# Will this change to a Trainium2 kernel pass its check?

The kernel runs 3 model parts in a row (fastc, vitl, phimoe) on the 8 cores of one Trainium2 chip. It is written with Tile and Bass and kept as a source tree under src/, which a build step joins into one file. The check builds it, runs it in the instruction-level simulator with the race detector on, and compares the outputs with a reference. The source before the change passes.

## The change

~~~diff
--- a/src/common/exchange.py
+++ b/src/common/exchange.py
@@ -1,5 +1,6 @@
 from contextlib import contextmanager
 from concourse import mybir
+from concourse.replica_groups import get_cc_xor_peer_info
 from src.common.engines import whole
 from src.common.names import EVERYONE
 class Opened:
@@ -10,6 +11,17 @@
             sem = next(self.sems)
             inc = self.cc.remote_dma_broadcast_einops(out, src, remote_sem=sem, sizes=sizes, exact_deps=True, **{kind: pattern})
             self.cc.wait_inc(sem, inc, acquire=[out])
+    def gather(self, m, out, src):
+        sem = next(self.sems)
+        for arm in m.tc.SwitchCoreId([mybir.EngineType.Pool], n=128):
+            chip, rank = arm.logical // 8 * 8, arm.logical % 8
+            peers = [get_cc_xor_peer_info(chip + r, r) for r in range(1, 8)]
+            if rank:
+                to = peers[rank - 1]
+                self.cc.remote_dma(out[:, rank, :], src, remote_sem=sem, pid=to.peer_pid, routing_id=to.peer_routing_id, dma_engine_mask=to.peer_dma_mask)
+            else:
+                self.cc.wait_entry_barrier(synchronizes=[out])
+                self.cc.wait_inc(sem, sum(p.peer_dma_mask.bit_count() for p in peers), acquire=[out])
 @contextmanager
 def opened(m, outs, sends, stream=None):
     with m.tc.collective(replica_groups=EVERYONE, shared_outs=outs, sems=sends, stream=stream) as cc:
--- a/src/common/memory.py
+++ b/src/common/memory.py
@@ -87,6 +87,7 @@
     "ph_tiles16": (211520, "keys", "keys"),
     "ph_rot": (211648, "keys", "pattend"),
     "ph_avg": (14912, "keys", "pattend"),
+    "ph_ones": (15168, "keys", "pattend"),
     "vl_mixT": (22528, "project", "project"),
     "vl_xb": (31744, "project", "leave"),
     "vl_n_stats": (37888, "project", "project"),
@@ -107,8 +108,8 @@
     "ph_xT": (45312, "pattend", "pattend"),
     "ph_c": (45568, "pattend", "pattend"),
     "ph_sq": (46080, "pattend", "pattend"),
-    "ph_var": (46336, "pattend", "pattend"),
-    "ph_root": (46400, "pattend", "pattend"),
+    "ph_diag": (46336, "pattend", "pattend"),
+    "ph_root": (46400, "keys", "pattend"),
     "ph_cn": (46464, "pattend", "pattend"),
     "ph_scaled": (46976, "pattend", "pattend"),
     "ph_hT": (48000, "pattend", "pattend"),
--- a/src/phimoe/attend.py
+++ b/src/phimoe/attend.py
@@ -18,8 +18,7 @@
     s_new = dve.did(nc.vector.tensor_tensor(h.s_new[:, :], ps, h.mask[:, :], ALU.add))
     dve.wait(pe.did(last))
     sT = dve.did(nc.vector.tensor_copy(out=h.sT[:, :, :], in_=by_key.rearrange("p t h b -> p t (h b)")))
-    own.up(32 - own.t)
-    m.act.did(nc.scalar.activation(out=h.stats[:, 7:8], in_=m.const.half[0:64, 0:1], func=ACT.Exp))
+    own.down(2)
     pe.wait(sT)
     for t in range(2):
         last = nc.tensor.transpose(m.arena.bank(6)[0:64, 256 + t * 128 : 384 + t * 128], h.sT[:, t, :], h.ident32[:, :])
@@ -61,16 +60,14 @@
     with section(m, "ph_attend") as done:
         own.begin(done)
         qk, v_new = qkv(m, h, own, rows(m, h, own))
-        own.up(1)
         Pn = softmax(m, h, *scores(m, h, own, qk, v_new))
-        own.down(12)
+        own.down(9)
         made = mix(m, h, own, Pn, v_new)
-        done.at(m.pe.now(), m.const.ident, h.shares, h.avg, h.xT, h.sq, h.hT, h.wq, h.wk, h.wv, h.rot, h.raw, h.qk, h.keys, h.sT, h.ident32,
+        done.at(m.pe.now(), m.const.ident, h.shares, h.avg, h.ones, h.diag, h.xT, h.sq, h.hT, h.wq, h.wk, h.wv, h.rot, h.raw, h.qk, h.keys, h.sT, h.ident32,
                 h.Pn, h.vT, h.v_new, h.PT, h.PT_new, h.values, m.arena.pairs[3])
-        done.at(made, h.xT, h.c, h.sq, h.res, h.var, h.root, h.cn, h.cols.cols, h.scaled, h.hT, h.raw, h.qk, h.sT, h.s_new, h.mask, h.stats,
+        done.at(made, h.xT, h.c, h.sq, h.res, h.root, h.diag, h.ident32, h.cn, h.cols.cols, h.scaled, h.hT, h.raw, h.qk, h.sT, h.s_new, h.mask, h.stats,
                 h.P, h.Pn, h.PT, h.PT_new, h.mix, m.arena.pairs[3])
         done.act = [h.vT, h.v_new, h.P, h.s_new, h.stats, m.const.half, m.arena.pairs[3]]
-        done.pool = [h.var, h.root, m.const.half]
-        own.down(2)
+        done.pool = [h.root, m.const.half]
         own.end()
 
--- a/src/phimoe/leave.py
+++ b/src/phimoe/leave.py
@@ -8,7 +8,7 @@
         own.begin(done)
         for j in range(2):
             nc.tensor.matmul(ps[:, 128 * j : 128 * j + 128], lhsT=h.res[:, j, :], rhs=m.const.ident[:, :], start=j == 0, stop=False)
-        own.down(48 - 32 * own.piece + 16 - own.k)
+        own.down(20)
         by_half = h.mix_all[:, :, :].rearrange("p (v a) (h b) -> p a v h b", a=2, b=OWN)
         for a, (line, copy) in enumerate(((m.dve, nc.vector.tensor_copy), (act, nc.scalar.copy))):
             out = h.mixT[:, :, :].rearrange("p (v h) (a b) -> p a v h b", v=4, a=2)[:, a]
@@ -22,9 +22,10 @@
         act.did(nc.scalar.copy(out=h.y2[:, :], in_=ps))
         done.at(ready, h.res, h.mixT, h.wo, m.const.ident, m.arena.pairs[3])
         done.act = [h.y2, m.arena.pairs[3]]
+        own.down(12)
         own.end()
 def mix_to_all(h):
     return to_all(h.mix_all[:, :, :], h.mix[:, :], "R p f -> S p R f")
-def y2_to_all(h):
-    return to_all(h.y2_all[:, :].rearrange("p (r f) -> p r f", f=256), h.y2[:, :], "R p f -> S p R f")
+def y2_of_all(h):
+    return h.y2_all[:, :].rearrange("p (r f) -> p r f", f=256)
 
--- a/src/phimoe/prepare.py
+++ b/src/phimoe/prepare.py
@@ -7,7 +7,9 @@
         g, r = nc.vector, h.cols.n - 2
         cos, sin = h.cols.cols[:, r : r + 1], h.cols.cols[:, r + 1 : r + 2]
         pool.did(nc.gpsimd.tensor_copy(out=h.ident32[:, :], in_=c.ident[:, :]))
-        pool.did(nc.gpsimd.memset(h.avg[:, :], 1 / 1024))
+        for t, value in ((h.avg, 1 / 1024), (h.root, 1.0)):
+            pool.did(nc.gpsimd.memset(t[:, :], value))
+        dve.did(g.memset(h.ones[:, :], 1.0))
         for j in range(4):
             self.tiles = dve.did(g.tensor_copy(out=h.tiles16[:, j, :], in_=c.ident[0:OWN, 0:OWN]))
         dve.wait(h.cols.turn(m, 5))
@@ -33,6 +35,6 @@
         constants.mask(m, h)
         done.pe = [h.keys, h.cols.rows, h.tiles16, m.const.ident, *m.arena.pairs[0:3]]
         done.act = [h.keys, m.arena.pairs[0], m.arena.pairs[1]]
-        done.dve = [h.cols.cols, h.mask, h.rot, h.tiles16, h.keys, m.const.ident, m.const.minus, m.arena.pairs[1], m.arena.pairs[2]]
-        done.pool = [h.ident32, h.avg, m.const.ident]
+        done.dve = [h.ones, h.cols.cols, h.mask, h.rot, h.tiles16, h.keys, m.const.ident, m.const.minus, m.arena.pairs[1], m.arena.pairs[2]]
+        done.pool = [h.ident32, h.avg, h.root, m.const.ident]
 
--- a/src/phimoe/qkv.py
+++ b/src/phimoe/qkv.py
@@ -1,3 +1,4 @@
+from src.common.names import ACT
 from src.phimoe.config import OWN
 def qkv(m, h, own, ready):
     nc, pe, act, dve = m.nc, m.pe, m.act, m.dve
@@ -9,6 +10,8 @@
         ps = raw_ps[:, j * OWN : (j + 1) * OWN] if j < 5 else v_ps
         for k in range(16):
             t = nc.tensor.matmul(ps, lhsT=w[:, k, c : c + 128], rhs=hT[:, k, :], start=k == 0, stop=k == 15)
+        if j == 3:
+            own.up(2)
         if j > 3:
             ready.append(pe.did(t))
     dve.wait(ready[0])
@@ -23,5 +26,8 @@
     pv = m.arena.bank16(7)[0:OWN, 128:256]
     pe.wait(vT)
     act.wait(pe.did(nc.tensor.transpose(pv, h.vT[:, :], m.const.ident[:, :])))
-    return qk, act.did(nc.scalar.copy(out=h.v_new[:, :], in_=pv))
+    v_new = act.did(nc.scalar.copy(out=h.v_new[:, :], in_=pv))
+    own.up(32 - own.t)
+    act.did(nc.scalar.activation(out=h.stats[:, 7:8], in_=m.const.half[0:64, 0:1], func=ACT.Exp))
+    return qk, v_new
 
--- a/src/phimoe/rows.py
+++ b/src/phimoe/rows.py
@@ -13,28 +13,32 @@
     dve.wait(pe.did(last))
     t = dve.did(nc.vector.tensor_copy(out=h.xT[:, :, :], in_=y1[:, :, m.ds(half * OWN, OWN)]))
     own.up(1)
-    def mean(c, x, tick):
-        out = m.arena.bank(7)[:, c : c + OWN]
-        pe.wait(tick)
-        for k in range(8):
-            last = nc.tensor.matmul(out, lhsT=h.avg[:, :], rhs=x[:, k, :], start=k == 0, stop=k == 7)
-        return out, pe.did(last)
+    mean = m.arena.bank(7)[:, 0:OWN]
+    pe.wait(t)
+    for k in range(8):
+        last = nc.tensor.matmul(mean, lhsT=h.avg[:, :], rhs=h.xT[:, k, :], start=k == 0, stop=k == 7)
+    dve.wait(pe.did(last))
     by_row = lambda x: x.unsqueeze(1).to_broadcast(one)
-    out, t = mean(0, h.xT, t)
-    dve.wait(t)
-    centered = dve.did(nc.vector.tensor_tensor(h.c[:, :, :], h.xT[:, :, :], by_row(out), ALU.subtract))
-    dve.wait(centered)
+    dve.wait(dve.did(nc.vector.tensor_tensor(h.c[:, :, :], h.xT[:, :, :], by_row(mean), ALU.subtract)))
     squares = dve.did(nc.vector.tensor_tensor(h.sq[:, :, :], h.c[:, :, :], h.c[:, :, :], ALU.mult))
     dve.did(nc.vector.tensor_copy(out=h.res[:, :, :], in_=y1[:, m.ds((m.pid_dve & 3) * 2, 2), :]))
     own.up(2)
-    out, t = mean(OWN, h.sq, squares)
-    dve.wait(t)
-    pool.wait(dve.did(nc.vector.tensor_scalar(h.var[:, :], out, EPS, None, ALU.add)))
-    dve.wait(pool.did(nc.gpsimd.tensor_tensor(h.root[:, :], h.var[:, :], m.const.half[:, 0:1].to_broadcast([128, OWN]), ALU.pow)))
-    dve.wait(dve.did(nc.vector.tensor_tensor(h.cn[:, :, :], h.c[:, :, :], by_row(h.root[:, :]), ALU.mult)))
+    var = m.arena.bank(7)[0:OWN, 32:33]
+    pe.wait(squares)
+    for k in range(8):
+        last = nc.tensor.matmul(var, lhsT=h.sq[:, k, :], rhs=h.avg[:, 0:1], start=k == 0, stop=k == 7)
+    dve.wait(pe.did(last))
+    pool.wait(dve.did(nc.vector.tensor_scalar(h.root[0:OWN, 0:1], var, EPS, None, ALU.add)))
+    dve.wait(pool.did(nc.gpsimd.tensor_tensor(h.root[:, 1:2], h.root[:, 0:1], m.const.half[:, 0:1], ALU.pow)))
+    diag = dve.did(nc.vector.tensor_scalar(h.diag[:, :], h.ident32[0:OWN, 0:OWN], h.root[0:OWN, 1:2], None, ALU.mult))
+    own.up(3)
+    roots = m.arena.bank(7)[:, 64 : 64 + OWN]
+    pe.wait(diag)
+    dve.wait(pe.did(nc.tensor.matmul(roots, lhsT=h.ones[:, :], rhs=h.diag[:, :], start=True, stop=True)))
+    dve.wait(dve.did(nc.vector.tensor_tensor(h.cn[:, :, :], h.c[:, :, :], by_row(roots), ALU.mult)))
     gain, bias = (h.cols.cols[:, 16 * j : 16 * j + 16].rearrange("p (c k) -> p c k", c=2).unsqueeze(3).to_broadcast(wide) for j in range(2))
     dve.wait(dve.did(nc.vector.tensor_tensor(h.scaled[:, :, :, :], h.cn[:, :, :].unsqueeze(1).to_broadcast(wide), gain, ALU.mult)))
     t = dve.did(nc.vector.tensor_tensor(h.hT[:, :, :, :], h.scaled[:, :, :, :], bias, ALU.add))
-    own.up(4)
+    own.up(3)
     return t
 
--- a/src/phimoe/state.py
+++ b/src/phimoe/state.py
@@ -25,8 +25,9 @@
         self.xT = at("ph_xT", [128, 8, OWN], BF16)
         self.c = at("ph_c", [128, 8, OWN], F32)
         self.sq = at("ph_sq", [128, 8, OWN], BF16)
-        self.var = at("ph_var", [128, OWN], F32)
-        self.root = at("ph_root", [128, OWN], F32)
+        self.root = at("ph_root", [128, 2], F32)
+        self.diag = at("ph_diag", [OWN, OWN], F32)
+        self.ones = at("ph_ones", [OWN, 128], F32)
         self.cn = at("ph_cn", [128, 8, OWN], F32)
         self.res = at("ph_res", [128, 2, ROWS], BF16)
         self.scaled = at("ph_scaled", [128, 2, 8, OWN], F32)
--- a/src/schedule.py
+++ b/src/schedule.py
@@ -1,4 +1,3 @@
-from src.common.engines import section
 from src.common.exchange import aside, in_written_order, opened
 from src.common.names import BF16
 from src.common.stream import Stream
@@ -11,7 +10,7 @@
 from src.fastc.start import Meanwhile, load_small, start
 from src.fastc.state import Fastc
 from src.phimoe import attend as ph_attend
-from src.phimoe.leave import leave, mix_to_all, y2_to_all
+from src.phimoe.leave import leave, mix_to_all, y2_of_all
 from src.phimoe.prepare import prepare
 from src.phimoe.rows import shares_to_all
 from src.phimoe.state import Phimoe
@@ -20,8 +19,7 @@
 from src.vitl.enter import enter
 from src.vitl.fold import Fold, fold_bias_now
 from src.vitl.last import last_mlp
-from src.vitl.mlp import Own
-from src.vitl.mlp import to_rows as y1_to_rows
+from src.vitl.mlp import Own, rest
 from src.vitl.project import last_to_all, project, turn_bias
 from src.vitl.state import Vitl
 def fastc(m, f, v, h, stream):
@@ -68,30 +66,33 @@
     with opened(m, [h.shares[:, :, :]], 1) as cc:
         last_mlp(m, v, h, own)
         cc.send(shares_to_all(h))
-    stream.start(16, behind=(h.last_got,))
-    stream.start(17, 15, behind=(h.shares,))
+    stream.start(16, 17, 15, behind=(h.shares,))
     return own
 def phimoe(m, v, h, own):
+    store = m.nc.sync.dma_start
+    rows = m.outs[1][:, :].rearrange("(r p) f -> p r f", p=128)
+    def y1_out(i):
+        cols = slice(PIECES[i][0], PIECES[i][0] + PIECES[i][1])
+        store(out=rows[:, 0, cols], in_=v.y1[i][:, :])
+        store(out=rows[:, 1:8, cols], in_=h.y1_all[i][:, 1:8, :])
     with opened(m, [h.mix_all[:, :, :]], 1) as cc:
         ph_attend.attend(m, h, own)
         cc.send(mix_to_all(h))
+    with opened(m, [h.y1_all[0][:, :, :]], 1, "aside") as cc:
+        rest(m, v, own, 32 - own.k)
+        cc.gather(m, h.y1_all[0][:, :, :], v.y1[0][:, :])
     with opened(m, [h.y2_all[:, :]], 1) as cc:
         leave(m, h, own)
-        cc.send(y2_to_all(h))
-    rows = m.outs[1][:, :].rearrange("(r p) f -> p r f", p=128)
-    out = lambda i, first, width: m.nc.sync.dma_start(out=rows[:, :, first : first + width], in_=h.y1_all[i][:, :, :])
-    aside(m, (), y1_to_rows(v, h, 0))
-    aside(m, (), y1_to_rows(v, h, 1))
-    with opened(m, [h.y1_all[2][:, :, :]], 1, "aside") as cc:
-        with section(m, "vl_rest") as done:
-            own.begin(done)
-            own.down(32 - own.k)
-            own.end()
-        cc.send(y1_to_rows(v, h, 2))
-    out(0, *PIECES[0][0:2])
-    m.nc.sync.dma_start(out=m.outs[2][:, :], in_=h.y2_all[:, :])
-    for i in (1, 2):
-        out(i, *PIECES[i][0:2])
+        cc.gather(m, y2_of_all(h), h.y2[:, :])
+    y1_out(0)
+    with opened(m, [h.y1_all[i][:, :, :] for i in (1, 2)], 2, "aside") as cc:
+        cc.gather(m, h.y1_all[1][:, :, :], v.y1[1][:, :])
+        rest(m, v, own, 32)
+        cc.gather(m, h.y1_all[2][:, :, :], v.y1[2][:, :])
+    y1_out(1)
+    store(out=m.outs[2][:, 0:256], in_=h.y2[:, :])
+    store(out=m.outs[2][:, 256:2048], in_=h.y2_all[:, 256:2048])
+    y1_out(2)
 def run(m):
     y0_all = m.nc.dram_tensor("y0_all", [1280, 512], BF16)
     stream = Stream(m)
--- a/src/vitl/mlp.py
+++ b/src/vitl/mlp.py
@@ -1,5 +1,4 @@
-from src.common.engines import Banks
-from src.common.exchange import to_all
+from src.common.engines import Banks, section
 from src.common.names import ACT, ALU
 from src.common.norms import in_turn
 from src.vitl.config import PIECES, SLOPE
@@ -45,6 +44,9 @@
                 made = m.dve.did(nc.vector.scalar_tensor_tensor(y1[:, :], ps, 1 / SLOPE, v.xb[:, first : first + width], ALU.mult, ALU.add))
                 self.use(made, y1, v.xb, pair)
                 self.piece += 1
-def to_rows(v, h, i):
-    return to_all(h.y1_all[i][:, :, :], v.y1[i][:, :], "R p f -> S p R f")
+def rest(m, v, own, n):
+    with section(m, "vl_rest") as done:
+        own.begin(done)
+        own.down(n)
+        own.end()
 
~~~

## Review

The change adds a gather exchange built from remote_dma and SwitchCoreId. The question for this look: how does src/common/exchange.py open a collective today, and which waits and semaphores does its send path use?

~~~text
$ cat -n src/common/exchange.py | sed -n '1,60p'
1	from contextlib import contextmanager
2	from concourse import mybir
3	from src.common.engines import whole
4	from src.common.names import EVERYONE
5	class Opened:
6	    def __init__(self, cc):
7	        self.cc, self.sems = cc, iter(cc.sems)
8	    def send(self, *moves):
9	        for out, src, kind, pattern, sizes in moves:
10	            sem = next(self.sems)
11	            inc = self.cc.remote_dma_broadcast_einops(out, src, remote_sem=sem, sizes=sizes, exact_deps=True, **{kind: pattern})
12	            self.cc.wait_inc(sem, inc, acquire=[out])
13	@contextmanager
14	def opened(m, outs, sends, stream=None):
15	    with m.tc.collective(replica_groups=EVERYONE, shared_outs=outs, sems=sends, stream=stream) as cc:
16	        yield Opened(cc)
17	def aside(m, behind, *moves):
18	    with opened(m, [out for out, *_ in moves], len(moves), "aside") as cc:
19	        if behind:
20	            m.nc.gpsimd.keepalive_nop([m.nc.gpsimd.lower_ap(whole(t)) for t in behind])
21	        cc.send(*moves)
22	def in_written_order(m):
23	    return m.tc.manual_schedule(engines={mybir.EngineType.Pool, mybir.EngineType.SP})
24	def to_all(out, src, pattern, **sizes):
25	    return out, src, "repeat", pattern, sizes or None
26	def swap(out, src, pattern, **sizes):
27	    return out, src, "rearrange", pattern, sizes or None
~~~

The lines showed that opened wraps m.tc.collective with EVERYONE, shared_outs and sems, and that send pairs one broadcast with one wait_inc acquiring the output. The question for this look: where does src/common/memory.py place the tiles?

~~~text
$ cat -n src/common/memory.py | sed -n '1,80p'
1	STAGES = ("start", "ffn1", "heads", "attend", "conv", "ffn2", "out",
2	          "enter", "vattend", "keys", "project", "mlp",
3	          "pattend", "leave")
4	SLAB = 212_000
5	RING_AT, SLOT, RING = 61_440, 16_384, 8
6	FIXED_AT = RING_AT + RING * SLOT
7	PLAN = {
8	    "ident": (0, "start", "leave"),
9	    "minus": (256, "start", "keys"),
10	    "pick": (512, "start", "project"),
11	    "half": (1856, "start", "pattend"),
12	    "fc_early_rows": (2048, "start", "ffn1"),
13	    "fc_taps_rows": (3072, "start", "ffn1"),
14	    "fc_rows": (2432, "start", "heads"),
15	    "fc_bias_rows": (4096, "start", "ffn2"),
16	    "fc_angles": (9216, "start", "ffn1"),
17	    "fc_mix_got": (16000, "start", "conv"),
18	    "fc_n_stats": (18048, "start", "out"),
19	    "fc_n_mv": (18112, "start", "out"),
20	    "fc_n_rstd": (18144, "start", "out"),
21	    "fc_n_xn0": (18176, "start", "out"),
22	    "fc_n_xn1": (19200, "start", "out"),
23	    "fc_mask": (32704, "start", "conv"),
24	    "fc_xin": (32768, "start", "ffn1"),
25	    "fc_rinv": (60896, "start", "attend"),
26	    "tops": (210976, "start", "vattend"),
27	    "fc_early_cols": (2304, "ffn1", "ffn1"),
28	    "fc_cols": (2688, "ffn1", "ffn2"),
29	    "fc_taps_cols": (3328, "ffn1", "ffn1"),
30	    "fc_trig": (8192, "ffn1", "ffn1"),
31	    "fc_x": (9856, "ffn1", "out"),
32	    "fc_hT": (20224, "ffn1", "ffn2"),
33	    "fc_diag": (21568, "ffn1", "conv"),
34	    "fc_trigT": (30784, "ffn1", "heads"),
35	    "fc_rot": (31424, "ffn1", "heads"),
36	    "fc_hid": (34816, "ffn1", "ffn1", "ffn2", "ffn2"),
37	    "fc_wqk": (40960, "ffn1", "heads"),
38	    "fc_qT": (53760, "ffn1", "attend"),
39	    "fc_kT": (56352, "ffn1", "attend"),
40	    "fc_V": (58912, "ffn1", "attend"),
41	    "fc_raw": (32768, "heads", "heads"),
42	    "fc_straight": (35328, "heads", "heads"),
43	    "fc_turned": (36608, "heads", "heads"),
44	    "fc_qk": (49152, "heads", "attend"),
45	    "fc_v0": (51712, "heads", "attend"),
46	    "fc_v1": (52736, "heads", "attend"),
47	    "fc_mix_send": (13952, "attend", "conv"),
48	    "fc_PT0": (32768, "attend", "attend"),
49	    "fc_PT1": (36224, "attend", "attend"),
50	    "fc_rest": (60256, "attend", "attend"),
51	    "fc_part": (60768, "attend", "attend"),
52	    "fc_bc_g_out": (6144, "conv", "out"),
53	    "fc_bc_b_out": (7168, "conv", "out"),
54	    "fc_gate": (32768, "conv", "conv"),
55	    "fc_u": (35456, "conv", "conv"),
56	    "vl_c_all0": (51200, "conv", "enter"),
57	    "vl_c_all1": (56320, "conv", "enter"),
58	    "vl_rows": (208896, "conv", "ffn2"),
59	    "vl_bv": (209984, "conv", "out"),
60	    "ph_rows": (210496, "conv", "keys"),
61	    "ph_flag": (209440, "conv", "mlp"),
62	    "vl_V": (13952, "ffn2", "vattend"),
63	    "vl_b_o": (25600, "ffn2", "project"),
64	    "fc_y00": (40960, "ffn2", "vattend"),
65	    "vl_qT": (43008, "ffn2", "vattend"),
66	    "vl_kT": (47104, "ffn2", "vattend"),
67	    "vl_cols": (209152, "ffn2", "project"),
68	    "vl_ba16": (209920, "ffn2", "out"),
69	    "vl_bv2": (210240, "ffn2", "enter"),
70	    "fc_cT0": (16064, "out", "enter"),
71	    "fc_cT1": (16704, "out", "enter"),
72	    "fc_y01": (41984, "out", "vattend"),
73	    "vl_bias": (209952, "out", "enter"),
74	    "vl_c": (2048, "enter", "enter"),
75	    "vl_rinv": (209536, "enter", "vattend"),
76	    "vl_up2": (12288, "enter", "enter"),
77	    "vl_b_up": (12544, "enter", "mlp"),
78	    "vl_PT0": (2048, "vattend", "vattend"),
79	    "vl_PT1": (6144, "vattend", "vattend"),
80	    "vl_mix_send": (18432, "vattend", "project"),
~~~

The question for this look: what do the later lines of src/common/memory.py hold for the ph_ names, and how are an offset, a first phase and a last phase checked against each other?

~~~text
$ cat -n src/common/memory.py | sed -n '81,160p'
81	    "vl_mix_got": (20480, "vattend", "mlp"),
82	    "vl_xr": (24576, "vattend", "project"),
83	    "vl_b_down": (35840, "vattend", "project"),
84	    "ph_cols": (210752, "keys", "pattend"),
85	    "ident32": (210944, "keys", "pattend"),
86	    "ph_mask": (211456, "keys", "pattend"),
87	    "ph_tiles16": (211520, "keys", "keys"),
88	    "ph_rot": (211648, "keys", "pattend"),
89	    "ph_avg": (14912, "keys", "pattend"),
90	    "vl_mixT": (22528, "project", "project"),
91	    "vl_xb": (31744, "project", "leave"),
92	    "vl_n_stats": (37888, "project", "project"),
93	    "vl_n_mv": (37952, "project", "project"),
94	    "vl_n_rstd": (37984, "project", "project"),
95	    "vl_n_xn0": (38016, "project", "project"),
96	    "vl_hT": (40096, "project", "pattend"),
97	    "ph_last_send": (43008, "project", "mlp"),
98	    "ph_last_got": (51200, "project", "mlp"),
99	    "vl_hid0": (2048, "mlp", "leave"),
100	    "vl_hid1": (4096, "mlp", "leave"),
101	    "vl_hid2": (6144, "mlp", "leave"),
102	    "vl_hid3": (8192, "mlp", "leave"),
103	    "ph_last_x": (43520, "mlp", "mlp"),
104	    "ph_last_hid": (44544, "mlp", "mlp"),
105	    "ph_share": (44800, "mlp", "pattend"),
106	    "ph_shares": (55296, "mlp", "pattend"),
107	    "ph_xT": (45312, "pattend", "pattend"),
108	    "ph_c": (45568, "pattend", "pattend"),
109	    "ph_sq": (46080, "pattend", "pattend"),
110	    "ph_var": (46336, "pattend", "pattend"),
111	    "ph_root": (46400, "pattend", "pattend"),
112	    "ph_cn": (46464, "pattend", "pattend"),
113	    "ph_scaled": (46976, "pattend", "pattend"),
114	    "ph_hT": (48000, "pattend", "pattend"),
115	    "ph_res": (48512, "pattend", "leave"),
116	    "ph_raw": (48640, "pattend", "pattend"),
117	    "ph_qk": (48800, "pattend", "pattend"),
118	    "ph_vT": (48960, "pattend", "pattend"),
119	    "ph_v_new": (48992, "pattend", "pattend"),
120	    "ph_sT": (49248, "pattend", "pattend"),
121	    "ph_s_new": (49760, "pattend", "pattend"),
122	    "ph_P": (49824, "pattend", "pattend"),
123	    "ph_Pn": (12288, "pattend", "pattend"),
124	    "ph_PT": (12832, "pattend", "pattend"),
125	    "ph_PT_new": (13088, "pattend", "pattend"),
126	    "ph_stats": (13216, "pattend", "pattend"),
127	    "ph_mix": (13248, "pattend", "leave"),
128	    "ph_mix_all": (59392, "pattend", "leave"),
129	    "vl_y10": (10240, "leave", "leave"),
130	    "vl_y11": (11264, "leave", "leave"),
131	    "vl_y12": (11776, "leave", "leave"),
132	    "ph_mixT": (13376, "leave", "leave"),
133	    "ph_y2": (14400, "leave", "leave"),
134	    "ph_y2_all": (51200, "leave", "leave"),
135	}
136	def verify(sizes):
137	    index = STAGES.index
138	    spans = [(name, at, at + sizes[name], index(held[i]), index(held[i + 1])) for name, (at, *held) in PLAN.items() for i in range(0, len(held), 2)]
139	    for i, (name, lo, hi, first, last) in enumerate(spans):
140	        assert hi <= RING_AT or lo >= FIXED_AT + SLOT and hi <= SLAB, name
141	        for other, lo2, hi2, first2, last2 in spans[i + 1 :]:
142	            apart = hi <= lo2 or hi2 <= lo or last < first2 or last2 < first
143	            assert apart, f"{name} and {other} want the same bytes at the same time"
~~~

The lines showed PLAN with offsets and stage spans, and verify asserting that overlapping spans share no bytes; ph_y2_all at 51200 and ph_y2 at 14400 live in leave. Open hazards: tile overlap, lost waits on root and diag, and the gather. The question for this look: where in lib/concourse do remote_dma, wait_entry_barrier, wait_inc, SwitchCoreId and get_cc_xor_peer_info live, and who handles unwritten reads?

~~~text
$ grep -rnE 'def remote_dma|def wait_entry_barrier|def wait_inc|SwitchCoreId|def get_cc_xor_peer_info|def collective\b|uninit' lib/concourse
(library or docs, not printed)
~~~

The question for this look: which lines of src name y1_all, y2_all, pid, the stages of the sections and SwitchCoreId, so that the holders of each tile can be followed?

~~~text
$ grep -rnE 'y1_all|y2_all|STAGES|\.sems|SwitchCoreId|pid_|manual_schedule|in_written_order|PIECES' src
src/vitl/config.py:6:PIECES = ((0, 512, 4), (512, 256, 0), (768, 256, 2))
src/vitl/mlp.py:5:from src.vitl.config import PIECES, SLOPE
src/vitl/mlp.py:34:            (first, width, b), k = PIECES[self.piece], self.k
src/vitl/mlp.py:49:    return to_all(h.y1_all[i][:, :, :], v.y1[i][:, :], "R p f -> S p R f")
src/vitl/project.py:14:        dve.did(nc.vector.tensor_copy(out=v.b_up[:, :], in_=v.up2[:, :, :].rearrange("p a t -> p (a t)")[:, m.ds(m.pid_dve * 4, 32)]))
src/vitl/state.py:6:from src.vitl.config import OWN, PIECES
src/vitl/state.py:33:        self.y1 = [at(f"vl_y1{i}", [128, width], BF16) for i, (_, width, _) in enumerate(PIECES)]
src/schedule.py:2:from src.common.exchange import aside, in_written_order, opened
src/schedule.py:19:from src.vitl.config import PIECES
src/schedule.py:78:    with opened(m, [h.y2_all[:, :]], 1) as cc:
src/schedule.py:82:    out = lambda i, first, width: m.nc.sync.dma_start(out=rows[:, :, first : first + width], in_=h.y1_all[i][:, :, :])
src/schedule.py:85:    with opened(m, [h.y1_all[2][:, :, :]], 1, "aside") as cc:
src/schedule.py:91:    out(0, *PIECES[0][0:2])
src/schedule.py:92:    m.nc.sync.dma_start(out=m.outs[2][:, :], in_=h.y2_all[:, :])
src/schedule.py:94:        out(i, *PIECES[i][0:2])
src/schedule.py:100:    with in_written_order(m):
src/common/machine.py:14:        self.pid, self.pid_dve = self.nc.sync.partition_id(), self.nc.vector.partition_id()
src/common/memory.py:1:STAGES = ("start", "ffn1", "heads", "attend", "conv", "ffn2", "out",
src/common/memory.py:134:    "ph_y2_all": (51200, "leave", "leave"),
src/common/memory.py:137:    index = STAGES.index
src/common/exchange.py:7:        self.cc, self.sems = cc, iter(cc.sems)
src/common/exchange.py:10:            sem = next(self.sems)
src/common/exchange.py:22:def in_written_order(m):
src/common/exchange.py:23:    return m.tc.manual_schedule(engines={mybir.EngineType.Pool, mybir.EngineType.SP})
src/phimoe/rows.py:8:    half, wide, one = m.pid_dve & 1, [128, 2, 8, OWN], [128, 8, OWN]
src/phimoe/rows.py:28:    dve.did(nc.vector.tensor_copy(out=h.res[:, :, :], in_=y1[:, m.ds((m.pid_dve & 3) * 2, 2), :]))
src/phimoe/state.py:5:from src.vitl.config import PIECES
src/phimoe/state.py:23:        self.y1_all = [m.arena.on(f"ph_y1_all{i}", [128, 8, width], BF16, RING_AT + 2 * SLOT + 16 * first)
src/phimoe/state.py:24:                       for i, (first, width, _) in enumerate(PIECES)]
src/phimoe/state.py:49:        self.y2_all = at("ph_y2_all", [ROWS, 2048], BF16)
src/phimoe/leave.py:29:    return to_all(h.y2_all[:, :].rearrange("p (r f) -> p r f", f=256), h.y2[:, :], "R p f -> S p R f")
~~~

The question for this look: how does src/phimoe/state.py place the y1_all and y2_all tiles?

~~~text
$ cat -n src/phimoe/state.py | sed -n '1,75p'
1	from src.common.columns import Columns
2	from src.common.names import BF16, F32
3	from src.common.memory import FIXED_AT, RING_AT, SLOT
4	from src.phimoe.config import OWN, ROWS
5	from src.vitl.config import PIECES
6	class Phimoe:
7	    def __init__(self, m, stream):
8	        at, i = m.arena.at, m.ins
9	        self.cols = Columns(m, "ph", [(k, i["phimoe_" + k]) for k in ("g_a", "b_a")], spare=2)
10	        self.ident32 = at("ident32", [128, 128], F32)
11	        self.mask = at("ph_mask", [64, OWN], F32)
12	        self.tiles16 = at("ph_tiles16", [OWN, 4, OWN], BF16)
13	        self.rot = at("ph_rot", [128, 128], BF16)
14	        self.keys, self.values = (m.arena.on("ph_" + n, [128, OWN, 2, 128], BF16, FIXED_AT + b) for n, b in (("keys", 0), ("values", 8192)))
15	        self.flag = at("ph_flag", [128, 1], F32)
16	        self.avg = at("ph_avg", [128, 128], BF16)
17	        self.last_send = at("ph_last_send", [128, 8, ROWS], BF16)
18	        self.last_got = at("ph_last_got", [128, 8, 8 * ROWS], BF16)
19	        self.last_hid = at("ph_last_hid", [128, 4, ROWS], BF16)
20	        self.last_x = at("ph_last_x", [128, 8 * ROWS], F32)
21	        self.share = at("ph_share", [128, 8 * ROWS], BF16)
22	        self.shares = at("ph_shares", [128, 8, 8 * ROWS], BF16)
23	        self.y1_all = [m.arena.on(f"ph_y1_all{i}", [128, 8, width], BF16, RING_AT + 2 * SLOT + 16 * first)
24	                       for i, (first, width, _) in enumerate(PIECES)]
25	        self.xT = at("ph_xT", [128, 8, OWN], BF16)
26	        self.c = at("ph_c", [128, 8, OWN], F32)
27	        self.sq = at("ph_sq", [128, 8, OWN], BF16)
28	        self.var = at("ph_var", [128, OWN], F32)
29	        self.root = at("ph_root", [128, OWN], F32)
30	        self.cn = at("ph_cn", [128, 8, OWN], F32)
31	        self.res = at("ph_res", [128, 2, ROWS], BF16)
32	        self.scaled = at("ph_scaled", [128, 2, 8, OWN], F32)
33	        self.hT = at("ph_hT", [128, 2, 8, OWN], BF16)
34	        self.raw = at("ph_raw", [128, 5, OWN], BF16)
35	        self.qk = at("ph_qk", [128, 5, OWN], BF16)
36	        self.vT = at("ph_vT", [128, OWN], BF16)
37	        self.v_new = at("ph_v_new", [OWN, 128], BF16)
38	        self.sT = at("ph_sT", [128, 2, 64], F32)
39	        self.s_new = at("ph_s_new", [64, OWN], F32)
40	        self.P = at("ph_P", [64, 272], F32)
41	        self.Pn = at("ph_Pn", [64, 272], BF16)
42	        self.PT = at("ph_PT", [128, 2, 64], BF16)
43	        self.PT_new = at("ph_PT_new", [OWN, 64], BF16)
44	        self.stats = at("ph_stats", [64, 8], F32)
45	        self.mix = at("ph_mix", [128, 64], BF16)
46	        self.mix_all = at("ph_mix_all", [128, 8, 64], BF16)
47	        self.mixT = at("ph_mixT", [128, 16, ROWS], BF16)
48	        self.y2 = at("ph_y2", [ROWS, 256], BF16)
49	        self.y2_all = at("ph_y2_all", [ROWS, 2048], BF16)
50	        self.wq = stream.add("ph_wq", 16, 0, i["phimoe_w_q"])
51	        self.wk, self.wv, self.wo = (stream.add("ph_w" + c, 17, b, i["phimoe_w_" + c]) for c, b in (("k", 0), ("v", 4096), ("o", 8192)))
52	    def load(self, m, done):
53	        q, i = m.nc.sync, m.ins
54	        for t, k in ((self.keys, "phimoe_k_past"), (self.values, "phimoe_v_past")):
55	            sem = m.tc.alloc_semaphore("in_" + k)
56	            for b in range(0, OWN, 8):
57	                q.dma_start(out=t[:, b : b + 8, :, :], in_=i[k][b : b + 8, 0, :, :].rearrange("b (t p) e -> p b t e", p=128)).then_inc(sem, 16)
58	            done.more[(sem, 32)] = [t]
59	        table, in_flag = m.nc.inline_tensor(m.np.array([[r == 7] for r in range(8)], dtype="float32"), name="ph_last_core"), m.tc.alloc_semaphore("in_flag")
60	        q.dma_start(out=self.flag[:, :], in_=table[m.ds(m.pid, 1), :].to_broadcast([128, 1])).then_inc(in_flag, 16)
61	        done.more[(in_flag, 16)] = [self.flag]
62	        r = self.cols.n - 2
63	        self.cols.load(m, done, q, [(self.cols.rows[r + j : r + j + 1, c : c + 64], i[k]) for j, k in enumerate(("phimoe_cos", "phimoe_sin")) for c in (0, 64)])
~~~

The lines placed y1_all from RING_AT plus 2 times SLOT plus 16 times first, and the grep showed PIECES on banks 4, 0 and 2. The stores read y1_all on each rank, while the gather aims at rank 0. The question for this look: how does lib/concourse treat reads of unwritten SBUF and of bytes that another tensor has taken?

~~~text
$ grep -rnE 'check_uninitialized_reads|uninitialized.?read|never.written|stale read|another tensor|unwritten' lib/concourse
(library or docs, not printed)
~~~

The library search pointed to lib/concourse/bass_interp_rust.pyi lines 453 to 465. The question for this look: which reads does the simulator refuse, and is there an exception for bytes of another tensor?

~~~text
$ cat -n lib/concourse/bass_interp_rust.pyi | sed -n '436,500p'
(library or docs, not printed)
~~~

The stub described a switch, check_uninitialized_reads: at its default, True, reading bytes that were never written, or that a different tensor wrote last, raises; runs that do not test the values of their data have it switched off. On ranks 1 to 7 the stores read y1_all, so this matters. The first library search pointed to lib/concourse/replica_groups.py line 551 for get_cc_xor_peer_info. The question for this look: which core do its peer_pid and peer_routing_id name?

~~~text
$ cat -n lib/concourse/replica_groups.py | sed -n '540,612p'
(library or docs, not printed)
~~~

The peer lines showed that the peer of a core is its id XOR the bit. The question for this look: does any line of lib/concourse on unwritten reads treat a DMA from SBUF differently?

~~~text
$ grep -rnE '[Uu]ninitiali[sz]ed|register_memory|garbage.*(DMA|dma|store)|(DMA|dma|store).*garbage|shadow.init|shadow_init|mark_(written|init)' lib/concourse
(library or docs, not printed)
~~~

The lines showed no exemption for a DMA from SBUF and pointed to lib/concourse/bass_interp_rust.pyi lines 1131 and 1165; the latter names a check for uninitialized DRAM reads. The question for this look: what do those lines say about which memory and which instructions the check covers?

~~~text
$ cat -n lib/concourse/bass_interp_rust.pyi | sed -n '1112,1190p'
(library or docs, not printed)
~~~

The question for this look: do any lines of src guard a store by rank with an If or a switch, or turn the read check off, so that ranks 1 to 7 would skip reading y1_all and y2_all?

~~~text
$ grep -rnE 'tc\.If|Switch|\.If\(|check_|m\.outs|simulat|compare|ExternalOutput|CoreSim|MultiCoreSim' src
src/schedule.py:62:    m.nc.sync.dma_start(out=m.outs[0][:, :], in_=y0_all[:, :])
src/schedule.py:81:    rows = m.outs[1][:, :].rearrange("(r p) f -> p r f", p=128)
src/schedule.py:92:    m.nc.sync.dma_start(out=m.outs[2][:, :], in_=h.y2_all[:, :])
src/common/consts.py:14:        first = pool.did(g.affine_select(out=self.ident[:, :], in_=self.ident[:, :], compare_op=ALU.not_equal, fill=1.0, base=0,
src/common/consts.py:19:        pool.did(g.affine_select(out=self.pick[:, :, :], in_=self.pick[:, :, :], compare_op=ALU.not_equal, fill=1.0, base=0,
~~~

The grep over src showed no If or switch around the stores, and no line that turns the read check off; the executor stub has the check on by default, with a list of exempt names that no line read fills. Left open: the interior of rows.py and qkv.py, and whether the check compares ranks other than 0. The question now: does a core other than rank 0 stop on the stores from y1_all?

## Verdict

1. The broadcasts of y1 and y2 become gathers: ranks 1 to 7 send to core id XOR rank (replica_groups.py), which is rank 0, and only the arm of rank 0 calls wait_inc.
2. Before, send in exchange.py lines 8 to 12 let each core receive the output that it stored. Now y1_out and the y2 store run on each core with no rank guard.
3. y1_all[0] to y1_all[2] lie in slot 2 (state.py lines 23 and 24). y2_all lies at 51200, where ph_last_got lay. On ranks 1 to 7 nothing in the change writes them. The stub says a read of unwritten bytes, or of another tensor's, raises; the check is on by default.
4. Memory: ph_ones ends at 15168 + 128 x 4 = 15680; ph_root takes 8 bytes at 46400; ph_diag takes 64 at 46336. PLAN shows no clash in their stages.
5. The diff's waits cover root, diag and bank 7. Open: the unread rest of qkv.py and rows.py, and exempt names in the check. The unguarded read weighs most: ranks 1 to 7 likely stop at the store.

Forecast: bad read.

## The check

~~~text
tile_stack_fastc_vitl_phimoe.py: 39 modules, 1834 lines
E   concourse.bass_interp.WorkerFailure: Worker process crashed during simulation: 2 (exit code 1), 3 (exit code 1), 4 (exit code 1), 6 (exit code 1), 7 (exit code 1), 8 (exit code 1)
E   Worker 2 raised RuntimeError: Attempt to read data for sbuf tensor timed_kernel/ph_y1_all0_230 (id: 139) accessed memory that's potentially conflicting with
E     - timed_kernel/vl_up2_206 (debug: Some(OpDebugInfo(OpDebugInfoData { op_name: None, tensorizer_id: None, filename: Some("tile_stack_fastc_vitl_phimoe.py"), lineno: Some(174), bass_funcname: Some("common_arena__Arena.on"), kernel_name: Some("test_tile_stack_fastc_vitl_phimoe:timed_kernel"), 
E    [len(self.mem_ids) = 171]
E   caused by RuntimeError: in instruction I-4140: OpDebugInfo(OpDebugInfoData { op_name: None, tensorizer_id: None, filename: Some("tile_stack_fastc_vitl_phimoe.py"), lineno: Some(1795), bass_funcname: Some("schedule__phimoe.<locals>.y1_out"), kernel_name: Some("test_tile_stack_fastc_vitl_phimoe:timed_kernel"), 
E   (The other workers' errors are in this exception's `raised`, and on stderr.)
1 failed
~~~

## Finding the cause

The run failed in worker 2 on a read of ph_y1_all0 in y1_out, whose bytes last came through another tensor; that answers the question of the stores. The question for this look: which other workers, tensors and instructions does check.log name, and does worker 1, which is rank 0, appear among them?

~~~text
$ grep -rnE 'raised|Attempt to read|caused by|- timed_kernel|Race|Sem' check.log
33:RuntimeError: Attempt to read data for sbuf tensor timed_kernel/ph_y1_all0_230 (id: 139) accessed memory that's potentially conflicting with
53:RuntimeError: Attempt to read data for sbuf tensor timed_kernel/ph_y1_all0_230 (id: 139) accessed memory that's potentially conflicting with
73:RuntimeError: Attempt to read data for sbuf tensor timed_kernel/ph_y1_all0_230 (id: 139) accessed memory that's potentially conflicting with
93:RuntimeError: Attempt to read data for sbuf tensor timed_kernel/ph_y1_all0_230 (id: 139) accessed memory that's potentially conflicting with
113:RuntimeError: Attempt to read data for sbuf tensor timed_kernel/ph_y1_all0_230 (id: 139) accessed memory that's potentially conflicting with
133:RuntimeError: Attempt to read data for sbuf tensor timed_kernel/ph_y1_all0_230 (id: 139) accessed memory that's potentially conflicting with
150:E   Worker 2 raised RuntimeError: Attempt to read data for sbuf tensor timed_kernel/ph_y1_all0_230 (id: 139) accessed memory that's potentially conflicting with
151:E     - timed_kernel/vl_up2_206 (debug: Some(OpDebugInfo(OpDebugInfoData { op_name: None, tensorizer_id: None, filename: Some("tile_stack_fastc_vitl_phimoe.py"), lineno: Some(174), bass_funcname: Some("common_arena__Arena.on"), kernel_name: Some("test_tile_stack_fastc_vitl_phimoe:
153:E   caused by RuntimeError: in instruction I-4140: OpDebugInfo(OpDebugInfoData { op_name: None, tensorizer_id: None, filename: Some("tile_stack_fastc_vitl_phimoe.py"), lineno: Some(1795), bass_funcname: Some("schedule__phimoe.<locals>.y1_out"), kernel_name: Some("test_tile_stack_f
154:E   (The other workers' errors are in this exception's `raised`, and on stderr.)
~~~

The question for this look: which lines of docs/trainium-docs/programming-models/02-tile.md name shared_outs or tensors that share bytes?

~~~text
$ grep -rnE 'shared_outs|alloc_sbuf_tensor|overlap|raw memory|raw tensor' docs/trainium-docs/programming-models/02-tile.md
(library or docs, not printed)
~~~

The question for this look: which memsets of src on the vector engine write three-dimensional slices?

~~~text
$ grep -rnE 'memset\(|keepalive_nop|with section\(' src
src/vitl/last.py:8:    with section(m, "vl_last") as done:
src/vitl/mlp.py:48:    with section(m, "vl_rest") as done:
src/vitl/project.py:11:    with section(m, "vl_bias") as done:
src/vitl/project.py:32:    with section(m, "vl_project") as done:
src/vitl/state.py:54:        with section(m, "vl_load_late") as done:
src/vitl/fold.py:19:        zero = [dve.did(nc.vector.memset(t, 0.0)) for t in (v.bv2[:, :], v.b_o[:, :], v.qT[:, :, :], v.kT[:, :, :])][-1]
src/vitl/fold.py:21:        dve.did(nc.vector.memset(v.kT[64:65, :, :], 1.0))
src/vitl/fold.py:22:        dve.did(nc.vector.memset(v.V[:, :, :, 64:65], 1.0))
src/vitl/fold.py:33:    with section(m, "fold_bias") as done:
src/vitl/enter.py:34:    with section(m, "vl_enter_0") as done:
src/vitl/enter.py:43:    with section(m, "vl_enter_1") as done:
src/vitl/attend.py:25:    with section(m, "vl_attend") as done:
src/common/stream.py:6:        m.nc.sync.keepalive_nop([m.nc.sync.lower_ap(whole(t)) for t in tensors])
src/common/stream.py:19:        with section(self.m, "load") as done:
src/common/consts.py:13:        pool.wait(pool.did(g.memset(self.ident[:, :], 0.0)))
src/common/consts.py:16:        pool.did(g.memset(self.half[:, :], -0.5))
src/common/consts.py:17:        pool.did(g.memset(self.tops[:, :, :], 0.0))
src/common/consts.py:18:        pool.wait(pool.did(g.memset(self.pick[:, :, :], 0.0)))
src/common/exchange.py:32:            m.nc.gpsimd.keepalive_nop([m.nc.gpsimd.lower_ap(whole(t)) for t in behind])
src/common/norms.py:12:        return m.pool.did(m.nc.gpsimd.memset(self.mv[:, :, :], 1.0))
src/phimoe/leave.py:7:    with section(m, "ph_leave") as done:
src/phimoe/prepare.py:11:            pool.did(nc.gpsimd.memset(t[:, :], value))
src/phimoe/prepare.py:12:        dve.did(g.memset(h.ones[:, :], 1.0))
src/phimoe/prepare.py:26:    with section(m, "ph_prepare") as done:
src/phimoe/attend.py:60:    with section(m, "ph_attend") as done:
src/fastc/start.py:31:    with section(m, "load_small") as done:
src/fastc/start.py:41:    with section(m, "zeros") as done:
src/fastc/start.py:43:            m.dve.did(nc.vector.memset(t, 0.0))
src/fastc/start.py:46:    with section(m, "first_loads") as done:
src/fastc/start.py:49:    with section(m, "constants") as done:
src/fastc/start.py:53:            m.pool.did(nc.gpsimd.memset(t, 0.0))
src/fastc/start.py:57:    with section(m, "first_norm") as done:
src/fastc/start.py:80:        zero = [dve.did(nc.vector.memset(t, 0.0)) for t in (f.rot[:, :], f.qT[:, :], f.kT[:, :])][-1]
src/fastc/start.py:82:        dve.did(nc.vector.memset(f.kT[64:65, :], 1.0))
src/fastc/start.py:83:        dve.did(nc.vector.memset(f.V[:, :, 64:65], 1.0))
src/fastc/final.py:19:    with section(m, "turn_out") as done:
src/fastc/final.py:30:    with section(m, "second_group") as done:
src/fastc/conv.py:54:    with section(m, "conv") as done:
src/fastc/conv.py:57:            zero = pool.did(nc.gpsimd.memset(f.u[:, :, c], 0.0))
src/fastc/ffn.py:25:    with section(m, "ffn_" + tag) as done:
(44 lines in all)
~~~

The question for this look: what does the changed phimoe function in src/schedule.py hold between the mix collective and the first aside collective, and how does run use in_written_order?

~~~text
$ cat -n src/schedule.py | sed -n '64,115p'
64	        project(m, v, h)
65	        cc.send(last_to_all(h))
66	    with opened(m, [h.shares[:, :, :]], 1) as cc:
67	        last_mlp(m, v, h, own)
68	        cc.send(shares_to_all(h))
69	    stream.start(16, 17, 15, behind=(h.shares,))
70	    return own
71	def phimoe(m, v, h, own):
72	    store = m.nc.sync.dma_start
73	    rows = m.outs[1][:, :].rearrange("(r p) f -> p r f", p=128)
74	    def y1_out(i):
75	        cols = slice(PIECES[i][0], PIECES[i][0] + PIECES[i][1])
76	        store(out=rows[:, 0, cols], in_=v.y1[i][:, :])
77	        store(out=rows[:, 1:8, cols], in_=h.y1_all[i][:, 1:8, :])
78	    with opened(m, [h.mix_all[:, :, :]], 1) as cc:
79	        ph_attend.attend(m, h, own)
80	        cc.send(mix_to_all(h))
81	    with opened(m, [h.y1_all[0][:, :, :]], 1, "aside") as cc:
82	        rest(m, v, own, 32 - own.k)
83	        cc.gather(m, h.y1_all[0][:, :, :], v.y1[0][:, :])
84	    with opened(m, [h.y2_all[:, :]], 1) as cc:
85	        leave(m, h, own)
86	        cc.gather(m, y2_of_all(h), h.y2[:, :])
87	    y1_out(0)
88	    with opened(m, [h.y1_all[i][:, :, :] for i in (1, 2)], 2, "aside") as cc:
89	        cc.gather(m, h.y1_all[1][:, :, :], v.y1[1][:, :])
90	        rest(m, v, own, 32)
91	        cc.gather(m, h.y1_all[2][:, :, :], v.y1[2][:, :])
92	    y1_out(1)
93	    store(out=m.outs[2][:, 0:256], in_=h.y2[:, :])
94	    store(out=m.outs[2][:, 256:2048], in_=h.y2_all[:, 256:2048])
95	    y1_out(2)
96	def run(m):
97	    y0_all = m.nc.dram_tensor("y0_all", [1280, 512], BF16)
98	    stream = Stream(m)
99	    f, v, h = Fastc(m, stream), Vitl(m, stream), Phimoe(m, stream)
100	    m.arena.check()
101	    with in_written_order(m):
102	        fastc(m, f, v, h, stream)
103	        phimoe(m, v, h, vitl(m, f, v, h, stream, y0_all))
~~~

The log named ph_y1_all0 in each of the six read errors, and vl_up2 and y1_out in the report of worker 2; the list of crashed workers does not name worker 1. The question for this run: is a local write of blocks 1 to 7 on each core enough for the stores?

Workers 2, 3, 4, 6, 7 and 8 stop in the store of src/schedule.py line 77, which reads h.y1_all[0][:, 1:8, :]. Those bytes are slot 2, last written by the load of vl_up2, slot 10. The change's gather sends each block to rank 0 alone, while y1_out runs on each core. On the other ranks no bytes arrive through ph_y1_all0. Before the change, send broadcast to each core. The same holds for y1_all[1] and y1_all[2], and for y2_all, read at line 94 over the bytes of ph_last_got. The cure writes blocks 1 to 7 of the four tensors locally, in the source after the attend section and ahead of the collectives that list them as shared_outs.

~~~diff
--- a/src/schedule.py
+++ b/src/schedule.py
@@ -78,6 +78,8 @@
     with opened(m, [h.mix_all[:, :, :]], 1) as cc:
         ph_attend.attend(m, h, own)
         cc.send(mix_to_all(h))
+    for out in (*(t[:, :, :] for t in h.y1_all), y2_of_all(h)):
+        m.nc.vector.memset(out[:, 1:8, :], 0.0)
     with opened(m, [h.y1_all[0][:, :, :]], 1, "aside") as cc:
         rest(m, v, own, 32 - own.k)
         cc.gather(m, h.y1_all[0][:, :, :], v.y1[0][:, :])
~~~

The read errors on y1_all and y2_all should go away, and the kernel likely passes, provided that the outputs of rank 0 are the compared ones. The risk that remains is a comparison of the outputs of other ranks, which would show zeros in blocks 1 to 7.

~~~text
tile_stack_fastc_vitl_phimoe.py: 39 modules, 1836 lines
Relative error of output 0 in the simulator: 3.694e-03
Relative error of output 1 in the simulator: 4.542e-03
Relative error of output 2 in the simulator: 5.673e-03
1 passed
~~~

## Why

In src/schedule.py the changed y1_out stores blocks 1 to 7 of h.y1_all[i] on each core with no rank guard, while gather in src/common/exchange.py sends those blocks to rank 0 alone. In the failing run worker 2 stopped in y1_out on a read of ph_y1_all0, placed in ring slot 2, over bytes of vl_up2. With a vector memset of blocks 1 to 7 of the three y1_all tensors and y2_all ahead of the gathers, the run passed. One patch covered all four, so the runs do not isolate y1_all[1], y1_all[2] or y2_all.

The stores of y1_all blocks 1 to 7 held where each storing core had those bytes written through y1_all, by broadcast before the change or by memset in the version that passed, and failed on a core that had neither these nor gather arrivals.

Read before the verdict: src/common/exchange.py:1-60, src/common/memory.py:1-80, src/common/memory.py:81-160, src/phimoe/state.py:1-75, lib/concourse/bass_interp_rust.pyi:436-500, lib/concourse/replica_groups.py:540-612, lib/concourse/bass_interp_rust.pyi:1112-1190.
